# Will this change to a Trainium2 kernel pass its check?

The kernel runs 3 model parts in a row (retnet, hunyuan, clip) on the 8 cores of one Trainium2 chip. It is written with Tile and Bass and kept as a source tree under src/, which a build step joins into one file. The check builds it, runs it in the instruction-level simulator with the race detector on, and compares the outputs with a reference. The source before the change passes.

## The change

~~~diff
--- a/src/hunyuan/config.py
+++ b/src/hunyuan/config.py
@@ -20,16 +20,17 @@
     }
 ORDER_QKV = """
 qk0 apply2 apply3 norm1 turn2 mo4 rs4 qkv2 apply4 qk1 mo5 rs5 norm2 qkv3 apply5 turn4 qk2 norm3
-qkv4 norm4 own qkv5 qk3 norm5 max1 qk4 qk5 modo
+qkv4 norm4 own qkv50 qk3 qkv51 norm5 max1 qk4 qk5 modo
 """
+QKV_CUT = 6
 ORDER_HEADS = """
 S00 S01 S02 warm3 R0 S10 S11 S12 E00 R1 M200 E01 M210 M201 E02 M211 M202 E10 M212 E11 V00 R2 M300 E12 V01 M310 M301
 E20 M311 V02 M302 E21 M312 V10 V11 R3 E22 V12 X0 E30 V20 E31 V21 E32 V22 V30 V31 V32 X1
 """
-ORDER_OUTPUT = "text kv0 kn0 kv1 kn1 vecs gateo base warm2 mix0 warm5 mix1 gain share open o0 o4 o8"
+ORDER_OUTPUT = "text kv0 kn0 kv1 kn1 vecs gain share gateo base warm4 mix0 warm2 mix1 open o0 o4 o8"
 ORDER_CROSS = """
-cq0 bco cq1 cn0 cs0 cq2 cn1 cs1 cq3 cn2 ct0 late cs2 cv0 cn3 ct1 cs3 cv1 ct2 modx land warm2 tx0 cv2 ct3
-co0 cv3 tx5 co5 tx8 warm1 co8
+cq0 bco cq1 cn0 cs0 cq2 cn1 cs1 cq3 cn2 ct0 late cs2 cv0 cn3 ct1 cs3 modx cv1 ct2 land warm2 tx0 cv2 ct3
+co0 cv3 tx5 co5 tx8 warm1 modf co8
 """
 PARTS = {0: 5, 5: 8, 8: KT}
 
--- a/src/hunyuan/ffn.py
+++ b/src/hunyuan/ffn.py
@@ -9,15 +9,17 @@
     L.s3 = L.keep("s3", [P, KT, 2], BF)
     two_parts(L, L.s3, L.modT[:, KT:2 * KT])
 @scoped
-def prepare_up(L):
-    nc, s3 = L.nc, L.s3
-    bps, L.bup = L.bank("bup", [P, HT, 2]), L.keep("bup", [P, HT])
+def shift_up(L):
+    L.bup_ps = L.bank("bup", [P, HT, 2])
     for kt in range(KT):
-        w = L.wup.row(kt)
-        products(L, [(bps[:, ht, :], w[:, 128 * ht:128 * ht + 128], s3[:, kt, :], ht == 0 and kt == 0, kt == KT - 1)
+        products(L, [(L.bup_ps[:, ht, :], L.wup.row(kt)[:, 128 * ht:128 * ht + 128], L.s3[:, kt, :], ht == 0 and kt == 0, kt == KT - 1)
                      for ht in range(HT)])
+@scoped
+def scale_up(L):
+    nc, L.bup = L.nc, L.keep("bup", [P, HT])
+    for kt in range(KT):
         nc.vector.tensor_scalar(L.wup.row(kt), L.wup.row(kt), L.modT[:, 2 * KT + kt:2 * KT + kt + 1], None, ALU.mult)
-    nc.vector.tensor_reduce(L.bup[:], bps[:], AXX, ALU.add)
+    nc.vector.tensor_reduce(L.bup[:], L.bup_ps[:], AXX, ALU.add)
     nc.vector.tensor_tensor(L.bup[:], L.bup[:], L.vec["b_up"], ALU.add)
 GATE_TILES = 3
 def own_features(L, engine):
--- a/src/hunyuan/layer.py
+++ b/src/hunyuan/layer.py
@@ -11,8 +11,8 @@
     centre, co_part, cq_group, cq_norm, cross_scores, cross_turn, cross_values, deviation, squares, turn_mix2,
 )
 from src.hunyuan.ffn import (
-    DOWN_COLS, down_empty, down_finish, down_matmul, down_sum, own_gate, prepare_up, residual_rows, split_gate, split_shift,
-    up_first, up_second,
+    DOWN_COLS, down_empty, down_finish, down_matmul, down_sum, own_gate, residual_rows, scale_up, shift_up, split_gate,
+    split_shift, up_first, up_second,
 )
 from src.hunyuan.loads import (
     EARLY, bias_rows, head_rows, plan_cond, plan_down, plan_late_vectors, plan_o, plan_square, plan_text, plan_up, plan_wmod,
@@ -98,7 +98,7 @@
     "open": loads_go_on, "o": o_group,
     "cq": cq_group, "bco": output_bias, "cn": cq_norm, "cs": cross_scores, "ct": cross_turn, "late": lambda L: L.stream.later("w_up", plan_up(L), L.Vall),
     "cv": cross_values, "tx": turn_mix2, "co": co_part,
-    "modx": lambda L: modulate(L, L.wm345, COLS[0:KT], L.heads_block, L.m345, "mod345"), "land": land,
+    "modx": lambda L: modulate(L, L.wm345, COLS[0:KT], L.heads_block, L.m345, "mod345"), "land": land, "modf": ffn_modulation,
 }
 def take_rows(L, handover, y):
     L.y, L.before = y, handover
@@ -119,7 +119,7 @@
     L.wcq, L.wco = square(L, {"w_cq": 4, "w_cq_late": 2}), square(L, {"w_co": 6})
     plan_cq, plan_co = plan_square(L, L.wcq, "w_cq", cut=2), plan_square(L, L.wco, "w_co")
     L.wm345, plan_m345 = plan_wmod(L, "w_mod345", 33 * 128, 33 * 128, pieces=3)
-    L.stream.prefetch("cross", [plan_o(L, slice(EARLY, None)), plan_cq, plan_co[:3], L.gate, plan_m345, plan_co[3:]])
+    L.stream.prefetch("cross", [plan_o(L, slice(EARLY, None)), plan_cq, L.gate, plan_co[:3], plan_m345, plan_co[3:]])
 def output(L):
     residual_tiles(L)
     run(L, ORDER_OUTPUT, STEPS)
@@ -133,17 +133,16 @@
     for i, (k0, k1) in enumerate(((0, 3), (3, KT))):
         block.share(L.cAll[0][:, :, k0:k1, :], L.cT[:, 0, k0:k1, :], f"first{i}")
     squares(L)
+    shift_up(L)
     deviation(L)
     block.share(L.rall[:], L.rstd[:], "rstd")
     block.share(L.cAll[1][:], L.cT[:, 1, :, :], "second")
     L.stream.later("w_down", plan_down(L), L.rall)
     L.nc.scalar.preload_act_table(ACTF.Gelu_apprx_tanh)
     ffn_tiles(L)
-    ffn_modulation(L)
-    prepare_up(L)
-    own_gate(L)
+    scale_up(L)
 def up(L):
-    up_first(L, lambda: residual_rows(L))
+    up_first(L, lambda: (own_gate(L), residual_rows(L)))
     L.recv = [L.take("recv", "recv", [P, 8, SL], BF) for _ in range(NT)]
     for ht in range(HT):
         up_second(L, ht)
--- a/src/hunyuan/qkv.py
+++ b/src/hunyuan/qkv.py
@@ -4,7 +4,7 @@
 from src.common.products import product, turn
 from src.common.tiles import spread
 from src.hunyuan.attention import early_max
-from src.hunyuan.config import D, E, KT, NT, SL
+from src.hunyuan.config import D, E, KT, NT, QKV_CUT, SL
 @scoped
 def ln_moments(L, tt):
     st = L.st[tt] = L.lnst.next()
@@ -32,14 +32,15 @@
             scale, shift = L.mod01[:, KT + kt:KT + kt + 1], L.mod01[:, kt:kt + 1]
             affine(L, act, L.hT[:, kt, 128 * tt:128 * (tt + 2)], tpv[:, kk, :], scale, shift)
 @scoped
-def qkv_matmul(L, tt):
-    qk, vv = L.bank("qk", [P, 2, SL]), L.bank("v", [P, SL])
-    for kt in range(KT):
+def qkv_matmul(L, tt, half=None):
+    if not half:
+        L.acc[tt] = L.bank("qk", [P, 2, SL]), L.bank("v", [P, SL])
+    qk, vv = L.acc[tt]
+    for kt in {None: range(KT), 0: range(0, QKV_CUT), 1: range(QKV_CUT, KT)}[half]:
         lhs, ends = L.hT[:, kt, 128 * tt:128 * tt + 128], kt == KT - 1
         for i in range(2):
             product(L, qk[:, i, :], [(lhs, L.wqkv[i][:, kt, :])], opens=i == 0 and kt == 0, closes=ends, shared=True)
-        product(L, vv[:], [(lhs, L.wqkv[2][:, kt, :])], opens=kt == 0, closes=ends)
-    L.acc[tt] = qk, vv
+        product(L, vv[:], [(lhs, L.wqkv[2][:, kt, :])], opens=kt == 0, closes=ends, shared=half is not None)
 @scoped
 def qkv_norm(L, tt):
     add = L.nc.vector.tensor_tensor
--- a/src/hunyuan/text.py
+++ b/src/hunyuan/text.py
@@ -21,11 +21,11 @@
     z = L.ztext.next()
     bias = L.bckv[:].rearrange("p (a e) -> p a e", e=E)
     L.nc.vector.tensor_tensor(z[:], kv[:].rearrange("p a (h e) -> p (a h) e", e=E), bias, ALU.add)
-    L.nc.gpsimd.tensor_copy(L.vc[:, i, :, 0:E], z[:, 2:4, :])
+    L.nc.vector.tensor_copy(L.vc[:, i, :, 0:E], z[:, 2:4, :])
     L.kz[i] = z
 @scoped
 def text_norm(L, i):
-    L.kn[i] = rms_heads(L, L.kz[i][:, 0:2, :], L.zntext.next()[:, 0:2, :])
+    L.kn[i] = rms_heads(L, L.kz[i][:, 0:2, :], L.zntext.next()[:, 0:2, :], L.nc.vector)
 @scoped
 def text_gain(L):
     tq = L.bank("textk", [P, 2, 2, 128], BF)
--- a/src/schedule.py
+++ b/src/schedule.py
@@ -6,7 +6,7 @@
 from src.retnet import layer as retnet
 BETWEEN = """
 r:x3 h:w0 h:begin0 h:small0 h:sq0 r:D0 r:X5 r:x2 r:x4 r:x5 r:n2 r:U2 h:index h:cond0 r:D1 h:mod0 r:F0 r:t2 r:n3 r:U3
-h:mod1 h:wo0 r:D2 h:mod2 r:F1 r:t3 r:n4 h:mod3 h:mo0 r:U4 h:store0 h:heads0 h:early0 h:bias0 r:D3 h:gains0 r:F2 r:t4 r:n5 h:mo1 r:U5
+h:mod1 h:wo0 r:D2 h:mod2 r:F1 r:t3 r:n4 h:mod3 h:mo0 r:U4 h:store0 h:heads0 h:early0 h:bias0 r:D3 h:gains0 r:t4 r:F2 r:n5 h:mo1 r:U5
 """
 LAST = """
 h:store1 h:tables0 h:rs0 h:rs1 r:D4 h:apply0 h:apply1 r:t5 h:finish0 r:D5 r:F3 h:turn0 r:F4 h:mo2 h:rs2
~~~

## Review

The diff splits prepare_up into shift_up and scale_up, so the PSUM bank "bup" is now opened before deviation and read only after ffn_tiles. Where in src/ are banks named, placed and shared, and which names lie with "bup"?

~~~text
$ grep -rnE 'bup|def bank|BANKS|\.bank\(|ffn_modulation|own_gate|prepare_up' src
src/retnet/start.py:13:    v, g = ([L.bank(kind, [P, DV]) for _ in FIRST] for kind in "vg")
src/retnet/start.py:14:    qk = [L.bank("qk", [P, 4, P]) for _ in range(2)]
src/retnet/start.py:139:        ps = L.bank("pre", [P, NB, P], BF)
src/retnet/project.py:10:            L.qk_ps[b] = L.bank("qk", [P, 4, P])
src/retnet/ffn.py:18:    ps = L.bank("x1", [P, NJ, P], BF)
src/retnet/ffn.py:39:    turn_strided(L, L.bank("hidT", [P, NE, P], BF), L.hid[b], NE, L.hidT[b])
src/retnet/retention.py:7:    L.st_ps[b] = [L.bank("st", [P, 4, P]) for _ in range(b // 4 + 1)]
src/retnet/retention.py:40:    turn_strided(L, L.bank("mixT", [P, NE, P], BF), L.mixg[b], NE, L.mixT[b])
src/hunyuan/cross.py:10:    acc = L.bank("cq", [P, 4, OWN])
src/hunyuan/cross.py:26:    ss = L.bank("cqn", [OWN, 4])
src/hunyuan/cross.py:34:        s = L.bank("cs", [OWN, 2, M_TXT])
src/hunyuan/cross.py:47:    tp = L.bank("cturn", [P, 8, OWN], BF)
src/hunyuan/cross.py:53:    pv, pt = L.bank("cpv", [OWN, 4, E + 1]), L.turned[g]
src/hunyuan/cross.py:60:    tp, m1 = L.bank("mix2", [P, 8, OWN], BF), PARTS[m0]
src/hunyuan/cross.py:67:        L.co_ps = [L.bank("co", [P, 4, OWN]) for _ in range(3)]
src/hunyuan/cross.py:77:    mean = L.bank("mean", [P, OWN])
src/hunyuan/cross.py:86:    var = L.bank("var", [P, OWN])
src/hunyuan/output.py:14:        tp = L.bank("xown", [P, 8, OWN], BF)
src/hunyuan/output.py:19:    tp = L.bank("mix", [P, KT, HALF], BF)
src/hunyuan/output.py:26:    acc = L.bank("o", [P, 4, OWN])
src/hunyuan/layer.py:14:    DOWN_COLS, down_empty, down_finish, down_matmul, down_sum, own_gate, prepare_up, residual_rows, split_gate, split_shift,
src/hunyuan/layer.py:79:def ffn_modulation(L):
src/hunyuan/layer.py:142:    ffn_modulation(L)
src/hunyuan/layer.py:143:    prepare_up(L)
src/hunyuan/layer.py:144:    own_gate(L)
src/hunyuan/text.py:15:        tp = L.bank("text", [P, 4, 256], BF)
src/hunyuan/text.py:31:    tq = L.bank("textk", [P, 2, 2, 128], BF)
src/hunyuan/plan.py:16:        keep_warm(self, self.bank("warm", [P, 512]), self.ones, n)
src/hunyuan/mod.py:8:    c = L.bank("cond", [P, 2])
src/hunyuan/mod.py:26:        self.ps = L.bank("mod", [P, len(pieces) * len(cols), 2])
src/hunyuan/mod.py:54:    ps = L.bank("bqkv", [P, 2, 512])
src/hunyuan/attention.py:8:    s, n, q0 = L.bank(kind, [P, 512]), keys.stop - keys.start, 128 * (3 * hf + i)
src/hunyuan/attention.py:12:    u, row, neg = L.units[n], L.bank("row", [P, 384]), L.negb.next()
src/hunyuan/attention.py:23:    st = L.bank("exp", [P, 2, 512])
src/hunyuan/attention.py:32:        u["pv"] = L.bank("pv", [P, 3, E + 1])
src/hunyuan/ffn.py:12:def prepare_up(L):
src/hunyuan/ffn.py:14:    bps, L.bup = L.bank("bup", [P, HT, 2]), L.keep("bup", [P, HT])
src/hunyuan/ffn.py:20:    nc.vector.tensor_reduce(L.bup[:], bps[:], AXX, ALU.add)
src/hunyuan/ffn.py:21:    nc.vector.tensor_tensor(L.bup[:], L.bup[:], L.vec["b_up"], ALU.add)
src/hunyuan/ffn.py:31:def own_gate(L):
(71 lines in all)
~~~

The grep showed "bup" opened at src/hunyuan/ffn.py:14 and its bank read at line 20, but gave no placement, since the listing was cut at 40 of 71 lines. What do the rest of ffn.py's functions, including own_gate, split_shift, split_gate, up_first and residual_rows, read and write, and on which engine?

~~~text
$ cat -n src/hunyuan/ffn.py | sed -n '1,80p'
1	import concourse.bass as bass
2	from src.common.names import ACTF, ALU, AXX, BF, P
3	from src.common.order import scoped
4	from src.common.products import product, products, summed, turn
5	from src.common.tiles import rows, spread
6	from src.hunyuan.config import D, HALF, HT, KT, OWN, SL
7	from src.hunyuan.mod import two_parts
8	def split_shift(L):
9	    L.s3 = L.keep("s3", [P, KT, 2], BF)
10	    two_parts(L, L.s3, L.modT[:, KT:2 * KT])
11	@scoped
12	def prepare_up(L):
13	    nc, s3 = L.nc, L.s3
14	    bps, L.bup = L.bank("bup", [P, HT, 2]), L.keep("bup", [P, HT])
15	    for kt in range(KT):
16	        w = L.wup.row(kt)
17	        products(L, [(bps[:, ht, :], w[:, 128 * ht:128 * ht + 128], s3[:, kt, :], ht == 0 and kt == 0, kt == KT - 1)
18	                     for ht in range(HT)])
19	        nc.vector.tensor_scalar(L.wup.row(kt), L.wup.row(kt), L.modT[:, 2 * KT + kt:2 * KT + kt + 1], None, ALU.mult)
20	    nc.vector.tensor_reduce(L.bup[:], bps[:], AXX, ALU.add)
21	    nc.vector.tensor_tensor(L.bup[:], L.bup[:], L.vec["b_up"], ALU.add)
22	GATE_TILES = 3
23	def own_features(L, engine):
24	    core = L.m.index(engine)
25	    return core * KT // 8 - core // 7, (core * KT % 8) * (SL // KT) + core // 7 * 128
26	def split_gate(L):
27	    L.m5 = L.keep("m5", [P, GATE_TILES, 2], BF)
28	    first, _ = own_features(L, L.nc.vector)
29	    two_parts(L, L.m5, L.modT[:, bass.ds(first + 3 * KT, GATE_TILES)])
30	@scoped
31	def own_gate(L):
32	    ps = L.bank("gate", [P, 4, 128])
33	    for i in range(GATE_TILES):
34	        product(L, ps[:, i, :], [(L.m5[:, i, j:j + 1].to_broadcast([P, 128]), L.ident[:]) for j in range(2)])
35	    _, at = own_features(L, L.nc.scalar)
36	    L.nc.scalar.copy(L.gsl[:], rows(ps[:])[:, bass.ds(at, SL)])
37	@scoped
38	def residual_rows(L):
39	    gb = L.keep("gb5", [P, KT])
40	    L.nc.vector.tensor_tensor(gb[:], L.modT[:, 3 * KT:4 * KT], L.vec["b_down"], ALU.mult)
41	    xb = L.take("xb", "xb", [P, KT, OWN], BF)
42	    L.nc.vector.tensor_tensor(xb[:], L.x2T[:], spread(gb[:], OWN), ALU.add)
43	    for m0, m1 in ((0, 6), (6, KT)):
44	        tp = L.bank("x2", [P, 8, 128], BF)
45	        turn(L, [(tp[0:OWN, m - m0, :], xb[:, m, :]) for m in range(m0, m1)])
46	        L.nc.scalar.copy(L.x2rows[:, 128 * m0:128 * m1], rows(tp[0:OWN, 0:m1 - m0, :]))
47	    L.cross_block.send(L.x2tok[:], L.x2rows[:], "x2tok", rearrange="R (t j) (S n) -> S (R j) t n", sizes={"j": 16, "n": SL})
48	def _up_term(L, hf, ht, kt):
49	    return L.wup.row(kt)[:, 128 * ht:128 * ht + 128], L.cAll[hf][:, :, kt, :]
50	def _up_finish(L, up, hf, ht):
51	    u = L.u3.next()
52	    L.nc.vector.tensor_tensor(u[:], up[:], L.rall[:, :, HALF * hf:HALF * hf + HALF], ALU.mult)
53	    dst = L.hid[:, ht, 3 * hf:3 * hf + 3, :].rearrange("p i (r j) -> p r i j", r=8)
54	    L.nc.scalar.activation(dst, u[:].rearrange("p r (i j) -> p r i j", j=16), ACTF.Gelu_apprx_tanh, bias=L.bup[:, ht:ht + 1])
55	@scoped
56	def up_first(L, meanwhile):
57	    ups = [L.bank("up", [P, 8, HALF]) for _ in range(HT)]
58	    for kt in range(KT):
59	        for ht in range(HT):
60	            product(L, ups[ht][:], [_up_term(L, 0, ht, kt)], opens=kt == 0, closes=kt == KT - 1)
61	    meanwhile()
62	    for ht in range(HT):
63	        _up_finish(L, ups[ht], 0, ht)
64	@scoped
65	def up_second(L, ht):
66	    _up_finish(L, summed(L, "up", [P, 8, HALF], [_up_term(L, 1, ht, kt) for kt in range(KT)]), 1, ht)
67	DOWN_COLS = slice(0, 512), slice(512, 1024), slice(1024, D)
68	@scoped
69	def down_matmul(L, host, tt, cols):
70	    n, d = cols.stop - cols.start, host.bank("mm", [P, 512])
71	    product(L, d[:, 0:n], [(L.hid[:, ht, tt, :], L.wdn.row(ht)[:, cols]) for ht in range(HT)])
72	    return d
73	@scoped
74	def down_empty(L, tt, d, part, cols):
75	    L.nc.scalar.copy(part[:, cols], d[:, 0:cols.stop - cols.start])
76	    if cols is DOWN_COLS[-1]:
77	        L.down_block.send(L.recv[tt][:], part[:], f"recv{tt}", rearrange="R p (S n) -> S p R n", sizes={"n": SL})
78	@scoped
79	def down_sum(L, host, tt):
80	    return summed(host, "t", [P, SL], [(L.ident[:], L.recv[tt][:, c, :]) for c in range(8)])
~~~

ffn.py showed that up_first opens HT "up" banks at line 57 and calls meanwhile at line 61 before lines 62-63 read them, and that own_gate opens a "gate" bank at line 32. From the layer.py hunks: where are split_shift, split_gate and ffn_modulation set?

~~~text
$ cat -n src/hunyuan/layer.py | sed -n '28,107p'
28	)
29	from src.hunyuan.qkv import ln_apply, ln_moments, ln_rstd, qk_turn, qkv_matmul, qkv_norm, turn_tiles
30	from src.hunyuan.text import text_gain, text_kv, text_norm, text_share, text_tiles, text_turn
31	COLS = [slice(128 * j, 128 * j + 128) for j in range(33)]
32	def begin(L, _):
33	    constants(L)
34	    norm_tiles(L)
35	def small_loads(L, _):
36	    L.stream.load(plan_cond(L) + bias_rows(L) + head_rows(L))
37	def qkv_weights(L):
38	    L.stream.load(plan_wqkv(L))
39	def first_square(L, _):
40	    L.wo = square(L, {"w_o_first": EARLY, "w_o_mid": 1, "w_o_late": 3})
41	    L.stream.load(plan_o(L, slice(0, EARLY), cut=4), depth=3)
42	def store_early(L, tt):
43	    L.stream.hold([L.before.landed[tt + 1]])
44	    L.before.store(tt)
45	def second_weights(L, _):
46	    L.wm2, plan_m2 = plan_wmod(L, "w_mod2", 22 * 128, 11 * 128)
47	    L.stream.load(plan_m2)
48	def begin_norm(L, _):
49	    qkv_tiles(L)
50	    L.nc.scalar.preload_act_table_set("natural_log_exp_and_others")
51	def first_weights(L, _):
52	    L.wm01, plan_m01 = plan_wmod(L, "w_mod01", 0, 22 * 128, pieces=2)
53	    L.stream.load(plan_m01)
54	def read_index(L):
55	    L.m.index(L.nc.vector)
56	def modulate(L, pieces, cols, block, every, name):
57	    part = L.keep("part_" + name, [P, every.shape[2]])
58	    mod_matvec(L, pieces, cols, part[:])
59	    block.share(every[:], part[:], name)
60	def modulate_first(L, n):
61	    if n == 0:
62	        L.first_mod = Matvec(L, L.wm01, [slice(t, D, KT) for t in range(KT)])
63	    L.first_mod.part(n)
64	    if n + 1 == L.first_mod.parts:
65	        part = L.keep("part_mod01", [P, L.m01.shape[2]])
66	        L.first_mod.total(part[:])
67	        L.before.block.share(L.m01[:], part[:], "mod01")
68	def finish_first(L, _):
69	    L.mod01 = L.keep("mod01", [P, 22])
70	    mod_finish(L, L.m01[:], L.mod01[:], L.b01[:])
71	def finish_mod(L, every, a, b):
72	    mod_finish(L, every, L.modT[:, a * KT:b * KT], L.vec["b_mod"][:, a * KT:b * KT])
73	def output_bias(L):
74	    L.nc.vector.tensor_tensor(L.x1T[:], L.x1T[:], spread(L.vec["b_co"], OWN), ALU.add)
75	def loads_go_on(L):
76	    L.heads_block.all_sent("sent_keys", 1, [L.kc])
77	    L.stream.open_gate(L.gate, L.kc, L.nc.gpsimd)
78	    L.heads_block.all_sent("sent_values", 1, [L.vc])
79	def ffn_modulation(L):
80	    finish_mod(L, L.m345[:], 1, 4)
81	    split_gate(L)
82	    split_shift(L)
83	def land(L):
84	    own_tiles(L)
85	    L.cross_block = open_block(L, [*L.cAll, L.rall, L.x2tok], "first0 first1 second rstd x2tok")
86	STEPS = {
87	    "w": first_weights, "small": small_loads, "wo": second_weights, "sq": first_square, "store": store_early, "begin": begin, "heads": lambda L, _: head_tiles(L), "tables": begin_norm, "cond": lambda L, _: silu_cond(L),
88	    "early": lambda L, _: turn_early_vectors(L), "bias": lambda L, _: spread_qkv_bias(L),
89	    "gains": lambda L, _: turn_head_vectors(L),
90	    "mod": modulate_first,
91	    "finish": finish_first, "mo": ln_moments, "rs": ln_rstd, "apply": ln_apply,
92	    "turn": turn_tiles, "qkv": qkv_matmul, "norm": qkv_norm, "own": share_own_rows, "index": read_index,
93	    "modo": lambda L: modulate(L, L.wm2, COLS[0:KT], L.heads_block, L.m2, "mod2"), "qk": qk_turn, "max": early_max,
94	    "E": exp_scores, "V": weigh_values, "M": maxima, "S": last_max, "R": max_row, "X": send_mix,
95	    "warm": lambda L, n: L.warm(n), "text": text_turn,
96	    "kv": text_kv, "kn": text_norm, "vecs": turn_vectors, "gateo": lambda L: finish_mod(L, L.m2[:], 0, 1),
97	    "base": residual_base, "mix": turn_mix, "gain": text_gain, "share": text_share,
98	    "open": loads_go_on, "o": o_group,
99	    "cq": cq_group, "bco": output_bias, "cn": cq_norm, "cs": cross_scores, "ct": cross_turn, "late": lambda L: L.stream.later("w_up", plan_up(L), L.Vall),
100	    "cv": cross_values, "tx": turn_mix2, "co": co_part,
101	    "modx": lambda L: modulate(L, L.wm345, COLS[0:KT], L.heads_block, L.m345, "mod345"), "land": land,
102	}
103	def take_rows(L, handover, y):
104	    L.y, L.before = y, handover
105	def project(L):
106	    attention_tiles(L)
107	    exchanged_tiles(L)
~~~

On the second half of the same file, since the layer.py hunks stand there too: what precedes shift_up, deviation and ffn_tiles, and which names run between the cross order and up?

~~~text
$ cat -n src/hunyuan/layer.py | sed -n '107,170p'
107	    exchanged_tiles(L)
108	    L.heads_block = open_block(
109	        L, [L.m2, L.m345, L.xown, L.Kall, L.Vall, *L.mixg], "mod2 mod345 xown keys values mix0 mix1 sent_keys sent_values")
110	    L.stream.hold([L.before.landed[NT - 1]])
111	    for tt in range(2, NT):
112	        L.before.store(tt)
113	    L.stream.prefetch("text", [plan_text(L), plan_late_vectors(L)])
114	    text_tiles(L)
115	    run(L, ORDER_QKV, STEPS)
116	def attention(L):
117	    run(L, ORDER_HEADS, STEPS)
118	    L.gate = L.stream.gate("keys_sent")
119	    L.wcq, L.wco = square(L, {"w_cq": 4, "w_cq_late": 2}), square(L, {"w_co": 6})
120	    plan_cq, plan_co = plan_square(L, L.wcq, "w_cq", cut=2), plan_square(L, L.wco, "w_co")
121	    L.wm345, plan_m345 = plan_wmod(L, "w_mod345", 33 * 128, 33 * 128, pieces=3)
122	    L.stream.prefetch("cross", [plan_o(L, slice(EARLY, None)), plan_cq, plan_co[:3], L.gate, plan_m345, plan_co[3:]])
123	def output(L):
124	    residual_tiles(L)
125	    run(L, ORDER_OUTPUT, STEPS)
126	def cross(L):
127	    L.x2T = L.xpT
128	    cross_tiles(L)
129	    run(L, ORDER_CROSS, STEPS)
130	def second_norm(L):
131	    block = L.cross_block
132	    centre(L)
133	    for i, (k0, k1) in enumerate(((0, 3), (3, KT))):
134	        block.share(L.cAll[0][:, :, k0:k1, :], L.cT[:, 0, k0:k1, :], f"first{i}")
135	    squares(L)
136	    deviation(L)
137	    block.share(L.rall[:], L.rstd[:], "rstd")
138	    block.share(L.cAll[1][:], L.cT[:, 1, :, :], "second")
139	    L.stream.later("w_down", plan_down(L), L.rall)
140	    L.nc.scalar.preload_act_table(ACTF.Gelu_apprx_tanh)
141	    ffn_tiles(L)
142	    ffn_modulation(L)
143	    prepare_up(L)
144	    own_gate(L)
145	def up(L):
146	    up_first(L, lambda: residual_rows(L))
147	    L.recv = [L.take("recv", "recv", [P, 8, SL], BF) for _ in range(NT)]
148	    for ht in range(HT):
149	        up_second(L, ht)
150	    L.handover = Handover(L, "handover.second", NT, SL)
151	    L.down_block = L.handover.open([f"{n}{tt}" for n in ("recv", "rows") for tt in range(NT)], also=L.recv)
152	SPARE = NT - 1
153	def down(L, host):
154	    for tt in range(NT):
155	        if tt == SPARE:
156	            yield Cost(("pe", 0.0))
157	            host.plan.phase(0)
158	        part = L.part.next()
159	        for i, cols in enumerate(DOWN_COLS):
160	            ends = i == len(DOWN_COLS) - 1
161	            yield Cost(("pe", 0.0029 * (cols.stop - cols.start)), bank="mm", rank=6 if tt == SPARE else 1,
162	                       sets=("made", tt) if ends else None)
163	            d = down_matmul(L, host, tt, cols)
164	            host.plan.later(Cost(("act", 0.6), rank=1, sets=("recv", tt) if ends else None, lag=4.5 + min(tt, 3)),
165	                            partial(down_empty, L, tt, d, part, cols))
166	            if ends:
167	                host.plan.later(Cost(("pool", 0.0), rank=1, sets=("sent", tt)), lambda: None)
168	def finish(L, host):
169	    for tt in range(NT):
170	        yield Cost(("pe", 0.75), bank="t", needs=[("recv", tt)], rank=0)
~~~

layer.py:79-82 put split_gate and split_shift, with m5 and s3, inside ffn_modulation, which moves from line 142 into the cross order as "modf", and ffn_tiles, which stood before it at line 141, now comes after it. Where are the placements of s3, m5, bup, gsl, modT, m345 and the bank kinds gate, bup, co, mean, var, x2 and up set?

~~~text
$ grep -rnE '"(s3|m5|bup|gsl|modT|gb5|gate|mean|var|x2|xb|m345)"|\b(s3|m5|bup|gsl|m345|modT|bup_ps|gb5|part_mod345|cqn|mean|var|gate|mix2|cpv|cturn)\b ?[:=]|def (keep|take|bank|index|ffn_tiles)\b' src
src/retnet/config.py:25:XPARTS = {"xa": (0, 2, 0), "xb": (2, 3, 0), "x1": (0, 3, 1), "x2": (0, 3, 2), "x3": (0, 3, 3)}
src/retnet/layer.py:20:    "ln": norm_stats, "gate": norm_gate, "M": send_mix, "T": turn_mix, "m": share_mix, "o": out_proj, "r": residual,
src/retnet/plan.py:74:def ffn_tiles(L):
src/hunyuan/cross.py:77:    mean = L.bank("mean", [P, OWN])
src/hunyuan/cross.py:86:    var = L.bank("var", [P, OWN])
src/hunyuan/layer.py:118:    L.gate = L.stream.gate("keys_sent")
src/hunyuan/plan.py:13:    def keep(self, name, shape, dtype=F32):
src/hunyuan/plan.py:18:    L.m01, L.m2, L.m345 = (L.keep(f"mall{n}", [P, 8, n]) for n in (22, 11, 33))
src/hunyuan/plan.py:22:    L.modT, L.gsl = L.keep("modT", [P, 66]), L.keep("gsl", [P, SL])
src/hunyuan/plan.py:74:def ffn_tiles(L):
src/hunyuan/ffn.py:9:    L.s3 = L.keep("s3", [P, KT, 2], BF)
src/hunyuan/ffn.py:13:    nc, s3 = L.nc, L.s3
src/hunyuan/ffn.py:14:    bps, L.bup = L.bank("bup", [P, HT, 2]), L.keep("bup", [P, HT])
src/hunyuan/ffn.py:27:    L.m5 = L.keep("m5", [P, GATE_TILES, 2], BF)
src/hunyuan/ffn.py:32:    ps = L.bank("gate", [P, 4, 128])
src/hunyuan/ffn.py:39:    gb = L.keep("gb5", [P, KT])
src/hunyuan/ffn.py:41:    xb = L.take("xb", "xb", [P, KT, OWN], BF)
src/hunyuan/ffn.py:44:        tp = L.bank("x2", [P, 8, 128], BF)
src/common/arena.py:21:    def bank(self, kind, shape, dtype):
src/common/arena.py:33:    def take(self, name, shape, dtype):
src/common/arena.py:54:    def take(self, area, name, shape, dtype=F32):
src/common/arena.py:60:    def bank(self, kind, shape, dtype=F32):
src/common/machine.py:13:    def index(self, engine):
src/common/planner.py:121:    def take(self, cost):
~~~

arena.py:21, 54 and 60 hold bank and take, plan.py:13 holds keep, and modT and gsl are kept at plan.py:22. From that pointer: how does arena.py place a bank kind in PSUM and a kept tile in SBUF, what does it do when too many are open, and are entries matched to a fixed plan?

~~~text
$ cat -n src/common/arena.py | sed -n '1,75p'
1	from src.common.memory import AREAS, END, TURNS, check
2	from src.common.names import BF, F32, U16
3	BANK = 2048
4	def width(shape, dtype):
5	    size = 2 if dtype in (BF, U16) else 4
6	    for n in shape[1:]:
7	        size *= n
8	    return -(-size // 32) * 32
9	class Arena:
10	    def __init__(self, tc, stack):
11	        check()
12	        self.sbuf = stack.enter_context(tc.sbuf_pool(name="arena", bufs=1))
13	        self.psum = stack.enter_context(tc.psum_pool(name="banks", bufs=1))
14	        self.serial, self.turns = 0, dict.fromkeys(TURNS, 0)
15	    def area(self, name):
16	        return Area(self, name, *AREAS[name][:2])
17	    def place(self, name, shape, dtype, offset):
18	        self.serial += 1
19	        assert offset + width(shape, dtype) <= END, name
20	        return self.sbuf.tile(shape, dtype, name=f"{name}_{self.serial}", offset=offset)
21	    def bank(self, kind, shape, dtype):
22	        self.serial += 1
23	        turn, self.turns[kind] = self.turns[kind], self.turns[kind] + 1
24	        bank, name = TURNS[kind][turn % len(TURNS[kind])], kind.replace(".", "_")
25	        return self.psum.tile(shape, dtype, name=f"{name}_{self.serial}", offset=BANK * bank)
26	class Area:
27	    def __init__(self, arena, name, start, size):
28	        self.arena, self.name, self.start, self.size = arena, name, start, size
29	        self.taken = 0
30	    def at(self, name, shape, dtype, offset=0):
31	        assert offset + width(shape, dtype) <= self.size, (self.name, name, offset, self.size)
32	        return self.arena.place(name, shape, dtype, self.start + offset)
33	    def take(self, name, shape, dtype):
34	        offset, self.taken = self.taken, self.taken + width(shape, dtype)
35	        return self.at(name, shape, dtype, offset)
36	    def ring(self, name, shape, dtype, n):
37	        offset, size = self.taken, width(shape, dtype)
38	        self.taken += n * size
39	        return Ring(self, name, [offset + k * size for k in range(n)], shape, dtype)
40	class Ring:
41	    def __init__(self, area, name, places, shape, dtype):
42	        self.area, self.name, self.places, self.shape, self.dtype, self.turn = area, name, places, shape, dtype, 0
43	    def next(self, shape=None):
44	        place, self.turn = self.places[self.turn % len(self.places)], self.turn + 1
45	        return self.area.at(self.name, shape or self.shape, self.dtype, place)
46	class Tenant:
47	    def __init__(self, arena, layer):
48	        self.arena, self.layer, self.areas = arena, layer, {}
49	    def area(self, name):
50	        full = name if name in AREAS else f"{self.layer}.{name}"
51	        if full not in self.areas:
52	            self.areas[full] = self.arena.area(full)
53	        return self.areas[full]
54	    def take(self, area, name, shape, dtype=F32):
55	        return self.area(area).take(name, shape, dtype)
56	    def at(self, area, name, shape, dtype=F32, offset=0):
57	        return self.area(area).at(name, shape, dtype, offset)
58	    def ring(self, area, name, shape, dtype, n):
59	        return self.area(area).ring(name, shape, dtype, n)
60	    def bank(self, kind, shape, dtype=F32):
61	        return self.arena.bank(f"{self.layer}.{kind}", shape, dtype)
~~~

For keep at plan.py:13 and for ffn_tiles at plan.py:74, from the pointer of that grep: which areas do the kept tiles and the tiles of ffn_tiles take?

~~~text
$ cat -n src/hunyuan/plan.py | sed -n '1,80p'
1	from src.common.arena import Tenant
2	from src.common.machine import Layer
3	from src.common.names import BF, F32, P
4	from src.common.products import keep_warm
5	from src.common.tiles import filled
6	from src.hunyuan.config import D, E, EPS, H, HALF, HT, KT, M_TXT, NT, OWN, SL, T
7	PER_TILE = "st xn acc qn kn kz wqkv squared weights turned"
8	class Hunyuan(Layer):
9	    def __init__(self, m, ins, out):
10	        super().__init__(m, Tenant(m.arena, "hunyuan"), ins, out)
11	        for name in PER_TILE.split():
12	            setattr(self, name, {})
13	    def keep(self, name, shape, dtype=F32):
14	        return self.take("keep", name, shape, dtype)
15	    def warm(self, n):
16	        keep_warm(self, self.bank("warm", [P, 512]), self.ones, n)
17	def modulation_tiles(L):
18	    L.m01, L.m2, L.m345 = (L.keep(f"mall{n}", [P, 8, n]) for n in (22, 11, 33))
19	def constants(L):
20	    L.ones = filled(L.nc.vector, L.keep("ones", [P, 512], BF), 1.0)
21	    L.eps = filled(L.nc.vector, L.keep("eps", [P, 1]), EPS)
22	    L.modT, L.gsl = L.keep("modT", [P, 66]), L.keep("gsl", [P, SL])
23	def head_tiles(L):
24	    nc = L.nc
25	    L.qT, L.kT = (L.take("qkv", n, [P, 2, T], BF) for n in ("qT", "kT"))
26	    L.V = L.take("qkv", "V", [P, NT, 2, E + 1], BF)
27	    nc.gpsimd.memset(L.qT[64:128, :, :], 0.0)
28	    nc.gpsimd.memset(L.kT[64:128, :, :], 0.0)
29	    nc.gpsimd.memset(L.kT[96:97, :, :], 1.0)
30	    nc.gpsimd.memset(L.V[:, :, :, E:E + 1], 1.0)
31	def exchanged_tiles(L):
32	    take, ring = (lambda *how: L.take("heads", *how)), (lambda *how: L.mem.ring("heads", *how))
33	    L.Kall = take("Kall", [P, 8, 2, M_TXT], BF)
34	    L.Vall = take("Vall", [P, 8, 2, 2, E + 1], BF)
35	    L.mixg = [take(f"mixg{hf}", [HALF, 8, SL], BF) for hf in range(2)]
36	    L.ztext, L.zntext = ring("ztext", [P, 4, E], F32, 2), ring("zntext", [P, 4, E], BF, 2)
37	    L.xown = take("xown", [OWN, 8, *L.before.slot], L.before.dtype)
38	    L.u = ring("u", [P, 4, OWN], F32, 2)
39	def norm_tiles(L):
40	    L.xh = L.mem.ring("norm", "xh", [P, D], BF, 4)
41	    L.lnst = L.mem.ring("keep", "lnst", [P, 3], F32, 4)
42	    L.triples = filled(L.nc.vector, L.keep("triples", [P, 6 * -(-KT // 2) * 2]), P // 2)
43	def qkv_tiles(L):
44	    L.hT = L.take("hT", "hT", [P, KT, T], BF)
45	    L.z, L.zn = L.mem.ring("z", "z", [P, 4, E], F32, 3), L.mem.ring("z", "zn", [P, 4, E], BF, 4)
46	    L.sq, L.ss = L.mem.ring("keep", "sq", [P, E], BF, 2), L.mem.ring("keep", "ss", [P, 4], F32, 4)
47	def attention_tiles(L):
48	    ring = L.mem.ring
49	    L.pt, L.mix = ring("scores", "pt", [P, NT, 384], BF, 3), ring("scores", "mix", [P, 3, SL], BF, 2)
50	    L.neg, L.negb = ring("keep", "neg", [P, 3, 2], F32, 4), ring("keep", "negb", [P, 3], BF, 4)
51	    L.rec = ring("keep", "rec", [P, 3], F32, 2)
52	    L.units = [{"id": (hf, h), "neg": L.neg.next()} for hf in range(2) for h in range(2)]
53	    for hf in range(2):
54	        L.units[2 * hf]["mix"] = L.units[2 * hf + 1]["mix"] = L.mix.next()
55	def residual_tiles(L):
56	    L.xpT, L.x1T = (L.take("residual", n, [P, KT, OWN]) for n in ("xpT", "x1T"))
57	    L.x1b, L.mixT = (L.take(n, n, [P, KT, OWN], BF) for n in ("x1b", "mixT"))
58	def cross_tiles(L):
59	    L.qc = L.take("own", "qc", [E, H, OWN], BF)
60	    take, ring = (lambda *how: L.take("cross", *how)), (lambda *how: L.mem.ring("cross", *how))
61	    L.p, L.cpt = ring("p", [OWN, 4, M_TXT], BF, 2), ring("cpt", [P, 8, OWN], BF, 2)
62	    L.mix2, L.mix2T = take("mix2", [OWN, H, E], BF), take("mix2T", [P, KT, OWN], BF)
63	    L.q2 = ring("q2", [E, 4, OWN], BF, 2)
64	    L.x2b, L.csq = take("x2b", [P, KT, OWN], BF), take("csq", [P, 2, KT, HALF], BF)
65	    L.cneg, L.crec = (L.mem.ring("keep", n, [OWN, 4], F32, 2) for n in ("cneg", "crec"))
66	    L.rq = L.keep("rq", [OWN, H])
67	def own_tiles(L):
68	    L.rstd = L.take("rstd", "rstd", [P, OWN])
69	    L.cT = L.take("own", "cT", [P, 2, KT, HALF], BF)
70	    L.x2rows = L.take("own", "x2rows", [OWN, D], BF)
71	    L.rall = L.take("own", "rall", [P, 8, OWN])
72	    L.x2tok = L.take("x2tok", "x2tok", [P, NT, SL], BF)
73	    L.cAll = [L.take("gathered", "cAll", [P, 8, KT, HALF], BF) for _ in range(2)]
74	def ffn_tiles(L):
75	    ring = L.mem.ring
76	    L.hid = L.take("hid", "hid", [P, HT, NT, P], BF)
77	    L.part, L.u3 = ring("part", "part", [P, D], BF, 3), ring("up", "u3", [P, 8, HALF], F32, 3)
78	    L.gated, L.o = ring("down", "gated", [P, SL], F32, 2), ring("o", "o", [P, SL], BF, NT)
~~~

arena.py:1 and 23-24 showed that TURNS of src/common/memory.py gives each bank kind a fixed list of banks cycled by turn, and arena.py:33-35 that keep only advances through its area. From that pointer: which banks do hunyuan's bup, gate, up, x2, mean, var, co, qk, v, mod and warm share?

~~~text
$ cat -n src/common/memory.py | sed -n '82,160p'
82	105952  7680   clip.recv             hunyuan.down      clip.layers
83	113632  25600  clip.w_down           clip.layers       clip.layers
84	139232  19456  clip.softmax          clip.start        clip.layers
85	160096  15360  clip.yall             hunyuan.up        clip.layers
86	175456 1536   clip.heads_a          hunyuan.down      clip.layers
87	211680 1152   clip.vown_a           hunyuan.down      clip.layers
88	176992 7040   clip.heads            clip.start        clip.layers
89	184032  3200   clip.x                clip.start        clip.layers
90	187232  6400   clip.hid              clip.start        clip.layers
91	193888  5120   clip.koth             hunyuan.down      clip.layers
92	199520  7680   clip.y                clip.start        clip.layers
93	207200  4480   clip.norm2            clip.start        clip.layers
94	"""
95	BANKS = """
96	retnet.v       0 7 6 0 0 0
97	retnet.g       5 4 3 2 2 6
98	retnet.qk      2 1 2 6 1 3
99	retnet.pre     0 5
100	retnet.st      2 7 1 7 5 7 2 4
101	retnet.mix     0 4 5 3 4 1
102	retnet.mixT    5 3 4 6 6 0
103	retnet.o       1 7 5 7 6 7
104	retnet.x1      5 3 2 3 2 7
105	retnet.u       4 5
106	retnet.hidT    1 6 6 6 6 6
107	retnet.d       0 1 2 3
108	retnet.sum     7
109	
110	hunyuan.cond   7
111	hunyuan.mod    7 7 3
112	hunyuan.bqkv   6
113	hunyuan.heads  7
114	hunyuan.vec    6
115	hunyuan.turn   0 1 2
116	hunyuan.qk     3 4
117	hunyuan.v      5 6
118	hunyuan.turnqk 7
119	hunyuan.max    0 1 2 3 4 5 0 1 2 0 1 5
120	hunyuan.half   0 1
121	hunyuan.exp    2 4
122	hunyuan.row    7
123	hunyuan.pv     6
124	hunyuan.text   0 1
125	hunyuan.kv     4 5
126	hunyuan.textk  6
127	hunyuan.xown   1 2
128	hunyuan.mix    3
129	hunyuan.o      0 1 2
130	hunyuan.cq     0 1
131	hunyuan.cqn    2
132	hunyuan.cs     3 4 7 3 0 1 4 7
133	hunyuan.cturn  5
134	hunyuan.cpv    6
135	hunyuan.mix2   2
136	hunyuan.co     0 1 7
137	hunyuan.mean   3
138	hunyuan.var    4
139	hunyuan.gate   5
140	hunyuan.bup    7
141	hunyuan.up     0 1 2 3 4 5
142	hunyuan.x2     6 7
143	hunyuan.warm   6 7 6 6 6 6
144	
145	clip.mm        0 1 2
146	clip.s         3 4
147	clip.t         6 7 5
148	"""
149	AREAS = {name: (int(lo), int(size), STAGES.index(a), STAGES.index(b))
150	         for lo, size, name, a, b in (line.split() for line in PLAN.splitlines() if line)}
151	TURNS = {kind: [int(b) for b in banks] for kind, *banks in (line.split() for line in BANKS.splitlines() if line)}
152	def check():
153	    for name, (lo, size, a, b) in AREAS.items():
154	        assert 0 <= lo and lo + size <= END and lo % 32 == 0 and a <= b, name
155	        for other, (lo2, size2, a2, b2) in AREAS.items():
156	            apart = lo + size <= lo2 or lo2 + size2 <= lo or b < a2 or b2 < a
157	            assert other == name or apart, (name, other)
158	    assert all(0 <= b < 8 for banks in TURNS.values() for b in banks)
~~~

memory.py:137-142 gives mean bank 3, var bank 4, gate bank 5, bup bank 7, up banks 0 to 5 and x2 banks 6 and 7. Own_gate now opens bank 5 inside up_first while HT up tiles stay open, so HT decides; it is imported from src/hunyuan/config.py by ffn.py:6. What is HT?

~~~text
$ cat -n src/hunyuan/config.py | sed -n '1,40p'
1	from src.common.names import ALL_AXES, P
2	T, D, H, E = 768, 1408, 16, 88
3	KT = D // P
4	NT = T // P
5	M_TXT, D_TXT = 256, 1024
6	HID = 6144 // 8
7	HT = HID // P
8	SL = D // 8
9	OWN = T // 8
10	HALF = OWN // 2
11	SCALE = 0.106600358
12	EPS = 1e-6
13	def input_shard_spec():
14	    cols, rows, vec = (None, ALL_AXES), (ALL_AXES, None), (ALL_AXES,)
15	    return {
16	        "cond": cols, "w_mod": rows,
17	        "w_q": cols, "w_k": cols, "w_v": cols, "b_q": vec, "b_k": vec, "b_v": vec,
18	        "w_ck": cols, "w_cv": cols, "b_ck": vec, "b_cv": vec,
19	        "w_up": cols, "b_up": vec, "w_down": rows,
20	    }
21	ORDER_QKV = """
22	qk0 apply2 apply3 norm1 turn2 mo4 rs4 qkv2 apply4 qk1 mo5 rs5 norm2 qkv3 apply5 turn4 qk2 norm3
23	qkv4 norm4 own qkv5 qk3 norm5 max1 qk4 qk5 modo
24	"""
25	ORDER_HEADS = """
26	S00 S01 S02 warm3 R0 S10 S11 S12 E00 R1 M200 E01 M210 M201 E02 M211 M202 E10 M212 E11 V00 R2 M300 E12 V01 M310 M301
27	E20 M311 V02 M302 E21 M312 V10 V11 R3 E22 V12 X0 E30 V20 E31 V21 E32 V22 V30 V31 V32 X1
28	"""
29	ORDER_OUTPUT = "text kv0 kn0 kv1 kn1 vecs gateo base warm2 mix0 warm5 mix1 gain share open o0 o4 o8"
30	ORDER_CROSS = """
31	cq0 bco cq1 cn0 cs0 cq2 cn1 cs1 cq3 cn2 ct0 late cs2 cv0 cn3 ct1 cs3 cv1 ct2 modx land warm2 tx0 cv2 ct3
32	co0 cv3 tx5 co5 tx8 warm1 co8
33	"""
34	PARTS = {0: 5, 5: 8, 8: KT}
~~~

config.py:2-8 make HT 6144 // 8 // 128 = 6, so the six up tiles take banks 0 to 5 and gate falls on the bank of ups[5], which line 63 of ffn.py still reads. What does the pool do with a tile placed at an offset over a live one, and which lines of lib/concourse decide it?

~~~text
$ grep -rnE 'offset.*(overlap|release|live)|overlap.*(release|tile|wait)|def (tile|release|_release|psum_pool|alloc|_alloc|tile_release)\b|released|[Dd]eadlock' lib/concourse
(library or docs, not printed)
~~~

The grep pointed to tile_scheduler.py:119-146, which deals with a deadlock, and tile_rust.pyi:75, but showed no rule for a tile placed over a live one. Which page of docs gives the rule for a tile at an explicit offset, and for reading a tile whose space is now another's?

~~~text
$ grep -rnE 'offset=|explicit offset|overlap.*(tile|older|earlier|live)|(older|earlier|previous|old) tile|slot_wait|last (use|access|read)|after (its|it is) release' docs
(library or docs, not printed)
~~~

The grep pointed to docs/trainium-docs/programming-models/02-tile.md:48 and 61; by line 48 tiles with offsets may overlap and a first write waits for earlier tiles there, but that line was cut. Does the page say whether that wait ends at the old tile's release or last user, and what a later read of the old tile brings?

~~~text
$ cat -n docs/trainium-docs/programming-models/02-tile.md | sed -n '44,72p'
(library or docs, not printed)
~~~

Line 48 says that a first write waits for the last use of the tile written earlier there; lines 62-63 show cases that stop the build. Gate is bank 5 and HT is 6, so gate waits for the vector read of ups[5]. Open: the scheduler's freedom to reorder (order.py unread), w_up and w_down loads, L.gate in the prefetch, retnet t4/F2, the split qkv sums. Does the check report a deadlock?

## Verdict

1. The change moves own_gate from second_norm (layer.py:144) into meanwhile of up_first (ffn.py:61), splits prepare_up, and moves ffn_modulation into the cross order.
2. Before, gate (bank 5, memory.py:139) was copied to gsl before the up tiles (memory.py:141) opened.
3. Now HT = 6 (config.py:6-7), so ups[0..5] occupy banks 0 to 5 when gate opens on bank 5. ups[5] is read later, at ffn.py:52. By 02-tile.md:48 the first write of gate waits for that read.
4. The read stands behind that of ups[3]. u3 has three slots (plan.py:77), so ups[3] needs the slot that the scalar Gelu of ht 0 (line 54) frees. In source order that Gelu follows the scalar copy of line 36, which needs gate. The cycle is gate, ups[5], u3 slot, Gelu, copy, gate.
5. The cycle fires if the scalar order is kept; order.py was not read, so this is likely, not proved.
6. bup holds bank 7 from shift_up to scale_up. mean and var lie on 3 and 4, and x2 reaches 7 later: closed. s3 and m5 come from keep, which only advances (arena.py:33-35): closed. The split qkv keeps one bank pair per tt: placement closed, shared flag open.
7. L.gate before plan_co, early w_up reads and retnet t4/F2 stay open, and weigh less.

Forecast: deadlock.

## The check

~~~text
tile_stack_retnet_hunyuan_clip_b.py: 50 modules, 3173 lines
E   concourse.bass_interp.DeadlockException: Deadlock detected!
E   Tile hunyuan_gate_705_4438 (needed by I-4439, InstMatmult from src/common/products.py:4) is waiting for a slot of tag 'offset=10240 bytes=2048 bufs=1 align_bytes=32' of pool 'banks' (bufs=1); all of that tag's slots are held by hunyuan_up_704_4370.
E   Tile u3_713_4477 (needed by I-4478, InstTensorTensor from src/hunyuan/ffn.py:54) is waiting for a slot of tag 'offset=106848 bytes=1536 bufs=1 align_bytes=32' of pool 'arena' (bufs=1); all of that tag's slots are held by u3_710_4468.
E   If the tiles on a line above must be live at the same time, raise bufs= for their tag or give some of them another tag.
E   If tiles on the same bytes must be live at the same time, give one of them other bytes, for example with offset= or a larger ring window.
Core 0 deadlocked waiting for tile slot hunyuan_gate_705_4438 (space=PSUM, bytes=262144, tag=Some("offset=10240 bytes=2048 bufs=1 align_bytes=32_banks_98")) in I-4439
Core 0 deadlocked waiting for tile slot u3_713_4477 (space=SB, bytes=196608, tag=Some("offset=106848 bytes=1536 bufs=1 align_bytes=32_arena_95")) in I-4478
(cores stuck: [0]; every core's waits and its program are in check.log)
1 failed
~~~

## Finding the cause

The check did report a deadlock: the gate tile of I-4439 waits for the bank at offset 10240, bank 5, held by an up tile, and a u3 tile waits behind it. Which instructions does check.log list as parked on the gate tile, the up tile, u3 and any further slot?

~~~text
$ grep -rnE 'gate_705|up_704|u3_7|x2_7|hunyuan_x2|waiting for (a|tile) slot' check.log
69891:Core 0 deadlocked waiting for tile slot hunyuan_gate_705_4438 (space=PSUM, bytes=262144, tag=Some("offset=10240 bytes=2048 bufs=1 align_bytes=32_banks_98")) in instruction I-4439
69892:Core 0 deadlocked waiting for tile slot u3_713_4477 (space=SB, bytes=196608, tag=Some("offset=106848 bytes=1536 bufs=1 align_bytes=32_arena_95")) in instruction I-4478
98344:E   Tile hunyuan_gate_705_4438 (needed by I-4439, InstMatmult from src/common/products.py:4) is waiting for a slot of tag 'offset=10240 bytes=2048 bufs=1 align_bytes=32' of pool 'banks' (bufs=1); all of that tag's slots are held by hunyuan_up_704_4370.
98345:E   Tile u3_713_4477 (needed by I-4478, InstTensorTensor from src/hunyuan/ffn.py:54) is waiting for a slot of tag 'offset=106848 bytes=1536 bufs=1 align_bytes=32' of pool 'arena' (bufs=1); all of that tag's slots are held by u3_710_4468.
~~~

Which calls in src/ take the kinds gate, x2, up, warm and bup or touch gsl, as the changed source now stands, so that a bank other than 5 can be chosen for gate without a live neighbour?

~~~text
$ grep -rnE 'gsl|own_gate|shift_up|scale_up|up_first|residual_rows|\.warm\(|"x2"|hunyuan\.(gate|x2|up|bup|warm|cpv|pv|mix2)' src
src/retnet/config.py:25:XPARTS = {"xa": (0, 2, 0), "xb": (2, 3, 0), "x1": (0, 3, 1), "x2": (0, 3, 2), "x3": (0, 3, 3)}
src/hunyuan/layer.py:14:    DOWN_COLS, down_empty, down_finish, down_matmul, down_sum, own_gate, residual_rows, scale_up, shift_up, split_gate,
src/hunyuan/layer.py:15:    split_shift, up_first, up_second,
src/hunyuan/layer.py:95:    "warm": lambda L, n: L.warm(n), "text": text_turn,
src/hunyuan/layer.py:136:    shift_up(L)
src/hunyuan/layer.py:143:    scale_up(L)
src/hunyuan/layer.py:145:    up_first(L, lambda: (own_gate(L), residual_rows(L)))
src/hunyuan/plan.py:22:    L.modT, L.gsl = L.keep("modT", [P, 66]), L.keep("gsl", [P, SL])
src/hunyuan/ffn.py:12:def shift_up(L):
src/hunyuan/ffn.py:18:def scale_up(L):
src/hunyuan/ffn.py:33:def own_gate(L):
src/hunyuan/ffn.py:38:    L.nc.scalar.copy(L.gsl[:], rows(ps[:])[:, bass.ds(at, SL)])
src/hunyuan/ffn.py:40:def residual_rows(L):
src/hunyuan/ffn.py:46:        tp = L.bank("x2", [P, 8, 128], BF)
src/hunyuan/ffn.py:58:def up_first(L, meanwhile):
src/hunyuan/ffn.py:86:    L.nc.vector.tensor_tensor(gated[:], total[:], L.gsl[:], ALU.mult)
src/schedule.py:33:    hunyuan.up(H)
src/common/memory.py:3:    "hunyuan.qkv hunyuan.attention hunyuan.query hunyuan.cross hunyuan.up hunyuan.down clip.start clip.layers"
src/common/memory.py:32:33984   384    hunyuan.rstd          hunyuan.cross     hunyuan.up
src/common/memory.py:34:34560   11072  hunyuan.own           hunyuan.query     hunyuan.up
src/common/memory.py:35:45632   2112   hunyuan.x2tok         hunyuan.query     hunyuan.down
src/common/memory.py:39:48384   16896  hunyuan.w_up          hunyuan.cross     hunyuan.up
src/common/memory.py:40:65280   8448   hunyuan.part          hunyuan.up        hunyuan.down
src/common/memory.py:41:79360   8448   hunyuan.residual      hunyuan.query     hunyuan.up
src/common/memory.py:47:88992   1408   hunyuan.down          hunyuan.up        hunyuan.down
src/common/memory.py:49:96160   2112   hunyuan.xb            hunyuan.up        hunyuan.up
src/common/memory.py:50:106848  4608   hunyuan.up            hunyuan.up        hunyuan.up
src/common/memory.py:54:113632  16896  hunyuan.gathered      hunyuan.cross     hunyuan.up
src/common/memory.py:65:176992  16896  hunyuan.w_down        hunyuan.up        hunyuan.down
src/common/memory.py:66:199520  9216   hunyuan.hid           hunyuan.up        hunyuan.down
src/common/memory.py:68:256     20480  clip.w_qkv            hunyuan.up        clip.layers
src/common/memory.py:69:20736   2560   clip.masks            hunyuan.up        clip.layers
src/common/memory.py:70:23296   2048   clip.small            hunyuan.up        clip.layers
src/common/memory.py:72:31744   2240   clip.first            hunyuan.up        clip.start
src/common/memory.py:81:98272   7680   clip.w_o              hunyuan.up        clip.layers
src/common/memory.py:85:160096  15360  clip.yall             hunyuan.up        clip.layers
src/common/memory.py:123:hunyuan.pv     6
src/common/memory.py:134:hunyuan.cpv    6
src/common/memory.py:135:hunyuan.mix2   2
src/common/memory.py:139:hunyuan.gate   5
(44 lines in all)
~~~

The scheduler's freedom to reorder stayed open. From the import of scoped at ffn.py:3: what does src/common/order.py do to the order of instructions and the scope that scoped opens around up_first and own_gate?

~~~text
$ cat -n src/common/order.py | sed -n '1,50p'
1	from src.common.names import DATA
2	def run(L, order, steps):
3	    for word in order.split():
4	        name = word.rstrip("0123456789")
5	        steps[name](L, *map(int, word[len(name):]))
6	def weave(order, layers):
7	    for word in order.split():
8	        name, step = word.split(":")
9	        L, steps = layers[name]
10	        run(L, step, steps)
11	def chain(*steps):
12	    def all_of_them(L, *digits):
13	        for step in steps:
14	            step(L, *digits)
15	    return all_of_them
16	def scoped(fn):
17	    def step(L, *args, **kw):
18	        tag = fn.__name__ + "_".join(str(a) for a in args if isinstance(a, (int, str)))
19	        with L.nc.named_scope(tag):
20	            return fn(L, *args, **kw)
21	    return step
22	def after(m, later, earlier, reason="loads go between the exchanges"):
23	    m.tc.add_manual_dep(later.ins, earlier.ins.name, DATA, reason=reason)
24	def beside(m, later, earlier, reason="other quadrants of the PSUM bank"):
25	    m.tc.declare_no_dep(later.ins, earlier.ins, reason=reason)
26	def seen_by(engine, tiles):
27	    return engine.keepalive_nop([engine.lower_ap(t[:]) for t in tiles])
~~~

check.log lists I-4439 and I-4478 parked on gate and u3 slots; the grep, cut at 40 of 44 lines, showed own_gate called at layer.py:145 and gate on bank 5 at memory.py:139, and order.py:16-21 shows that scoped calls its function inside a named scope. Banks 6 and 7 lie outside the up list. Does gate on bank 6 let the build order the kernel and the check pass?

The message names the gate tile of I-4439, which waits for the slot at offset 10240, bank 5, held by an up tile. HT is 6 (config.py:6-7), so the six tiles of up_first fill banks 0 to 5 until _up_finish reads them. Layer.py:145 of the change calls own_gate inside meanwhile, before those reads, while memory.py:139 still puts gate on bank 5. Gate waits for the vector read of the last up tile. That read follows the fourth, whose u3 slot (a ring of three) waits for the first Gelu on the scalar engine, which follows the copy of gate in source order. The u3 slot named second, needed by I-4478, is that second wait. Before the change own_gate ran ahead of up_first, so bank 5 was free.

~~~diff
--- a/src/common/memory.py
+++ b/src/common/memory.py
@@ -136,7 +136,7 @@
 hunyuan.co     0 1 7
 hunyuan.mean   3
 hunyuan.var    4
-hunyuan.gate   5
+hunyuan.gate   6
 hunyuan.bup    7
 hunyuan.up     0 1 2 3 4 5
 hunyuan.x2     6 7
~~~

The build likely finds no cycle: gate on bank 6 waits for earlier users of that bank, and the first x2 tile, also on bank 6, waits for the scalar copy of gate, which waits for no up tile. The check likely passes; the shared flag of the split qkv sums and the moved loads stay unproved.

~~~text
tile_stack_retnet_hunyuan_clip_b.py: 50 modules, 3173 lines
Relative error of output 0 in the simulator: 4.580e-03
Relative error of output 1 in the simulator: 5.369e-03
Relative error of output 2 in the simulator: 6.714e-03
1 passed
~~~

## Why

The change calls own_gate in the meanwhile of up_first (src/hunyuan/ffn.py), with six up tiles opened on banks 0 to 5 and not yet read by _up_finish, while src/common/memory.py kept gate on bank 5. The build stopped in Tile's scheduler with two waits: the gate tile for the slot at offset 10240 (5 × 2048), held by an up tile, and a u3 tile for a slot held by an earlier u3 tile, whose Gelu stands after the copy of gate on the scalar engine in source order. Moving gate alone to bank 6 passed, which bears out the shared bank; no run isolates the u3 ring or scalar order. In these runs gate failed on bank 5 when opened among six unread up tiles; on bank 5 before them, or on bank 6 among them, it held.

Read before the verdict: src/hunyuan/ffn.py:1-80, src/hunyuan/layer.py:28-107, src/hunyuan/layer.py:107-170, src/common/arena.py:1-75, src/hunyuan/plan.py:1-80, src/common/memory.py:82-160, src/hunyuan/config.py:1-40, docs/trainium-docs/programming-models/02-tile.md:44-72.
